# Will this change to a Trainium2 kernel pass its check?

The kernel runs 3 model parts in a row (mamba780, stable3, mt5d) on the 8 cores of one Trainium2 chip. It is written with Tile and Bass and kept as a source tree under src/, which a build step joins into one file. The check builds it, runs it in the instruction-level simulator with the race detector on, and compares the outputs with a reference. The source before the change passes.

## The change

~~~diff
--- a/src/mt5d/source.py
+++ b/src/mt5d/source.py
@@ -1,16 +1,11 @@
 from src.common.arena import BF16
 from src.mt5d import config as c
 class Source:
-    def __init__(self, g, p, tickets):
-        self.g, self.p, self.tickets, self.count, self.free, self.open = g, p, tickets, 0, {}, g.open
+    def __init__(self, g, p):
+        self.g, self.p, self.count, self.free = g, p, 0, {}
     def turn(self, engines):
         g, p = self.g, self.p
         nc, pe, act, dve = g.nc, g.pe, g.act, g.dve
-        if self.open is not g.open:
-            self.open, self.free, self.tickets = g.open, {}, ()
-        for ticket in self.tickets:
-            nc.tensor.wait_ge(*ticket)
-        self.tickets = ()
         for letter in engines:
             kt, side = self.count, self.count % 2
             ps = g.arena.bank(6 + side, BF16)[:, :c.MEM]
@@ -24,26 +19,26 @@
             self.free[side] = count.sem, count.up(copy(p.mt[:, kt, :], ps))
             self.count += 1
         g.finished(p.mem, p.mt, g.consts.ident, g.arena.pairs[3])
-def project(g, p, ready=()):
-    nc, pe, act, dve = g.nc, g.pe, g.act, g.dve
-    for ticket in ready:
-        nc.tensor.wait_ge(*ticket)
-    for half in range(2):
-        ps = g.arena.bank(6 + half)[:, :c.MEM // 2]
+    def keys(self, g, half):
+        p, nc, pe, act = self.p, g.nc, g.pe, g.act
+        ps = g.arena.bank(7)[:, :c.MEM // 2]
         cols = slice(c.MEM // 2 * half, c.MEM // 2 * (half + 1))
         for kt in range(c.KT):
             last = nc.tensor.matmul(ps, p.wck[:, kt, :], p.mt[:, kt, cols], start=kt == 0, stop=kt == c.KT - 1)
         done = pe.up(last)
         nc.scalar.wait_ge(pe.sem, done)
-        keys = act.up(nc.scalar.copy(p.ckt[:, cols], ps))
-    ps = g.arena.bank(7)[:, :c.MT * c.OWN].rearrange("p (m c) -> p m c", m=c.MT)
-    nc.tensor.wait_ge(act.sem, keys)
-    for m in range(c.MT):
-        for kt in range(c.KT):
-            last = nc.tensor.matmul(ps[:, m, :], p.mt[:, kt, 128 * m:128 * m + 128], p.wcv[:, kt, :], start=kt == 0, stop=kt == c.KT - 1)
-    done = pe.up(last)
-    nc.vector.wait_ge(pe.sem, done)
-    for i, cols in enumerate((slice(0, 64), slice(64, 96))):
-        dve.up(nc.vector.tensor_copy(p.cv[:, :, i, cols], ps[:, :, cols]))
-    g.finished(p.mt, p.wck, p.ckt, p.wcv, p.cv, g.arena.pairs[3])
+        self.kept = act.up(nc.scalar.copy(p.ckt[:, cols], ps))
+        g.finished(p.mt, p.wck, p.ckt, g.arena.pairs[3])
+    def values(self):
+        g, p = self.g, self.p
+        nc, pe, act = g.nc, g.pe, g.act
+        ps = g.arena.bank(7)[:, :c.MT * c.OWN].rearrange("p (m c) -> p m c", m=c.MT)
+        for m in range(c.MT):
+            for kt in range(c.KT):
+                last = nc.tensor.matmul(ps[:, m, :], p.mt[:, kt, 128 * m:128 * m + 128], p.wcv[:, kt, :], start=kt == 0, stop=kt == c.KT - 1)
+        done = pe.up(last)
+        nc.scalar.wait_ge(pe.sem, done)
+        for i, cols in enumerate((slice(0, 64), slice(64, 96))):
+            act.up(nc.scalar.copy(p.cv[:, :, i, cols], ps[:, :, cols]))
+        g.finished(p.mt, p.wcv, p.cv, g.arena.pairs[3])
 
--- a/src/schedule.py
+++ b/src/schedule.py
@@ -55,7 +55,7 @@
     with g.section("mamba out"):
         finish.finish(g, m)
     x.gather(m.y0[:], m.y[:], "R p c -> S p R c")
-    nc.scalar.dma_start(out=by_core(outs[0][:, :]), in_=m.y0[:])
+    nc.gpsimd.dma_start(out=by_core(outs[0][:, :]), in_=m.y0[:])
     with g.section("turn b"):
         turns.turn("ADADADADAD")
 def stable(g, m, s, t, at, x, ins, outs, turns):
@@ -70,6 +70,7 @@
         turns.turn("DADAD")
         project.project(g, s, at, range(2, 5))
         v_loads = s_load.cache(g, s.v[:5], ins["stable3_v_past"])
+        nc.sync.wait_ge(g.pe.sem, at.h_read)
         s_load.out_weights(g, s, ins, at, at.pid)
         nc.sync.wait_ge(*own)
         nc.sync.wait_ge(g.dve.sem, at.h)
@@ -82,13 +83,19 @@
         for n in range(sc.THIRDS):
             scores.scores(g, s, at, turns, n)
             softmax.softmax(g, s, at, n)
-        values.new_weights(g, s, at)
         for n in range(sc.THIRDS):
             values.values(g, s, at, v_loads, n)
+        values.new_weights(g, s, at)
         values.finish(g, s, at)
+        nc.sync.wait_ge(g.pe.sem, at.scored)
+        t_load.rows(g, ins, "mem", t.mem)
+        t_load.heads(g, ins, at.pid, ("w_ck", "w_cv"), (t.wck, t.wcv))
     x.gather(s.every[:, :32 * sc.B].rearrange("p (r h b) -> p r h b", r=8, h=sc.HEADS), s.mix[:], "R p h b -> S p R h b")
+    src = source.Source(g, t)
+    with g.section("source"):
+        prepare.prepare(g, t)
+        src.turn("ADADAD")
     with g.section("head out"):
-        prepare.prepare(g, t)
         out.out(g, s, s.y_head, s.x_head, s.wo_head, 2, sc.HEAD_OUT)
         nc.sync.wait_ge(g.pe.sem, g.pe.n)
         t_load.heads(g, ins, at.pid, ("w_q", "w_k", "w_v"), (t.wq, t.wk, t.wv))
@@ -96,27 +103,23 @@
     with g.section("rest out"):
         out.out(g, s, s.y_rest, s.x_rest, s.wo_rest, 4, sc.REST_OUT)
     x.gather(t.rests[:], s.y_rest[:], "R p c -> S p R c")
-    nc.scalar.dma_start(out=by_core(outs[1][:, :768]), in_=t.x[:])
-    nc.scalar.dma_start(out=by_core(outs[1][:, 768:1536]), in_=t.rests[:, :, :sc.MID_OUT])
-    nc.scalar.dma_start(out=by_core(outs[1][:, 1536:]), in_=t.rests[:, :, sc.MID_OUT:])
-def decoder(g, t, at, x, ins, outs):
+    return src
+def decoder(g, t, at, x, ins, outs, src):
     nc = g.nc
     every1, every2 = (e[:].rearrange("p (r t) -> p r t", r=8) for e in (t.every1, t.every2))
     with g.section("own attention"):
         t_norm.norm(g, t, at, t.x, 0)
         nc.sync.wait_ge(g.pe.sem, g.pe.n)
-        mem = t_load.rows(g, ins, "mem", t.mem)
         own_attention.projections(g, t, at)
-        src = source.Source(g, t, mem)
+        src.keys(g, 0)
         own_attention.scores(g, t, at)
+        src.keys(g, 1)
         own_attention.mix(g, t, at)
-        t_load.heads(g, ins, at.pid, ("w_ck", "w_cv"), (t.wck, t.wcv))
         t_load.out_weights(g, ins, "w_o", t.wo)
         t_load.heads(g, ins, at.pid, ("w_cq",), (t.wcq,))
     x.gather(every1, t.mix[:], "R p t -> S p R t")
-    with g.section("source"):
-        src.turn("ADADAD")
-        source.project(g, t, src.free.values())
+    with g.section("source values"):
+        src.values()
     with g.section("cross attention"):
         halves = add_out.add_out(g, t, at, t.every1, t.wo, t.x, t.x1)
         t_norm.norm(g, t, at, t.x1, 1, halves)
@@ -143,6 +146,9 @@
         forward.activate(g, t, at)
         forward.parts(g, t, at)
     x.deal(t.every3[:], t.parts[:], "R p S c -> S p R c")
+    nc.sync.dma_start(out=by_core(outs[1][:, :768]), in_=t.x[:])
+    nc.sync.dma_start(out=by_core(outs[1][:, 768:1536]), in_=t.rests[:, :, :sc.MID_OUT])
+    nc.sync.dma_start(out=by_core(outs[1][:, 1536:]), in_=t.rests[:, :, sc.MID_OUT:])
     with g.section("last"):
         forward.finish(g, t)
     x.gather(t.last[:], t.y[:], "R p c -> S p R c")
@@ -150,10 +156,9 @@
 def run(g, m, s, t, x, ins, outs):
     at = SimpleNamespace(pb={})
     m.g_o = g.vectors.add(ins["mamba780_g_o"])
-    s.gain, s.bias = (g.vectors.add(ins["stable3_" + name]) for name in ("g_a", "b_a"))
     t.gains = [g.vectors.add(ins["mt5d_" + name]) for name in ("g_a", "g_c", "g_m")]
     turns = keys.Keys(g, s)
     mamba(g, m, s, at, x, ins, outs, turns)
-    stable(g, m, s, t, at, x, ins, outs, turns)
-    decoder(g, t, at, x, ins, outs)
+    src = stable(g, m, s, t, at, x, ins, outs, turns)
+    decoder(g, t, at, x, ins, outs, src)
 
--- a/src/stable3/load.py
+++ b/src/stable3/load.py
@@ -3,16 +3,16 @@
 def vectors(p, ins):
     def get(name):
         return ins["stable3_" + name]
-    loads = []
+    loads = [(p.gb, p.gb[:, i, :], get(name).rearrange("(p k) -> p k", k=c.KT)) for i, name in enumerate(("g_a", "b_a"))]
     for i, name in enumerate(("cos", "sin")):
         for s in range(2):
             loads.append((p.turn, p.turn[:, i, c.ROT * s:c.ROT * (s + 1)], get(name)[0:1, :].to_broadcast([c.B, c.ROT])))
     return loads
 def projections(g, p, ins):
     for i, tile in enumerate(p.w):
-        rows = slice(128 * c.GROUP * i, 128 * c.GROUP * (i + 1))
         for j, name in enumerate(("w_q", "w_k", "w_v")):
-            g.stream.load(tile, tile[:, :, c.OWN * j:c.OWN * (j + 1)], ins["stable3_" + name][rows, :].rearrange("(k p) c -> p k c", p=128))
+            rows = ins["stable3_" + name].rearrange("(p k) c -> p k c", k=c.KT)[:, c.GROUP * i:c.GROUP * (i + 1), :]
+            g.stream.load(tile, tile[:, :, c.OWN * j:c.OWN * (j + 1)], rows)
 def cache(g, tiles, source, start=0):
     tickets = []
     for first in range(c.IN_TILE * start, c.IN_TILE * len(tiles), c.IN_LOAD):
--- a/src/stable3/norm.py
+++ b/src/stable3/norm.py
@@ -6,6 +6,7 @@
     nc, k, act, dve, pool = g.nc, g.consts, g.act, g.dve, g.pool
     x = y0[:].rearrange("p r c -> p (r c)")
     at.sin = pool.up(nc.gpsimd.tensor_scalar(p.turn[:, 1, :c.ROT], p.turn[:, 1, :c.ROT], -1.0, None, Alu.mult))
+    at.gain = pool.up(nc.gpsimd.tensor_copy(p.gain[:], p.gb[:]))
     sums = dve.up(nc.vector.tensor_reduce(p.sums[:], x.rearrange("p (i c) -> p i c", i=3), Axis.X, Alu.add))
     nc.vector.wait_ge(dve.sem, sums)
     mean = dve.up(nc.vector.scalar_tensor_tensor(p.sums[:], p.sums[:], 1.0, p.weights[:], Alu.mult, Alu.mult, accum_out=p.mean[:]))
@@ -18,26 +19,27 @@
     log = act.up(nc.scalar.activation(p.log[:], p.var[:], Act.Ln, scale=1.0 / c.D, bias=k.eps6[:]))
     nc.scalar.wait_ge(act.sem, log)
     at.rstd = act.up(nc.scalar.activation(p.rstd[:], p.log[:], Act.Exp, scale=-0.5))
-    g.finished(y0, p.sums, p.weights, p.mean, p.h, p.sq, p.var, p.log, p.rstd, p.turn, k.eps6)
+    g.finished(y0, p.sums, p.weights, p.mean, p.h, p.sq, p.var, p.log, p.rstd, p.turn, p.gain, p.gb, k.eps6)
 def norm(g, p, at, y0):
-    nc, k, pe, act, dve = g.nc, g.consts, g.pe, g.act, g.dve
+    nc, k, pe, act, dve, pool = g.nc, g.consts, g.pe, g.act, g.dve, g.pool
     x = y0[:].rearrange("p r c -> p (r c)")
     nc.vector.wait_ge(act.sem, at.rstd)
-    for third, bank in enumerate((0, 1, 5)):
-        cols = slice(512 * third, 512 * third + 512)
-        h = at.h = dve.up(nc.vector.tensor_scalar(p.h[:, cols], x[:, cols], p.mean[:], p.rstd[:], Alu.add, Alu.mult))
-        nc.tensor.wait_ge(dve.sem, h)
+    for out, cols in ((slice(0, c.INNER), slice(0, c.INNER)), (slice(c.INNER, c.D), slice(0, c.REPEAT))):
+        at.h = dve.up(nc.vector.tensor_scalar(p.h[:, out], x[:, cols], p.mean[:], p.rstd[:], Alu.add, Alu.mult))
+    nc.tensor.wait_ge(dve.sem, at.h)
+    nc.vector.wait_ge(pool.sem, at.gain)
+    nc.scalar.wait_ge(pool.sem, at.gain)
+    for bank, tiles in ((0, range(0, 7)), (1, range(7, 13)), (5, range(13, c.KT))):
         ps = g.arena.bank(bank, BF16)
-        for i in range(4):
-            turned = nc.tensor.transpose(ps[:, 128 * i:128 * i + 128], p.h[:, 512 * third + 128 * i:512 * third + 128 * i + 128], k.ident[:])
-        done = pe.up(turned)
-        engine = nc.scalar if bank == 1 else nc.vector
-        engine.wait_ge(pe.sem, done)
-        for kt in [*range(4 * third, 4 * third + 4), *range(4 * third + 12, min(4 * third + 16, c.KT))]:
-            src, gain, bias = ps[:, 128 * (kt % 12 % 4) + 32:128 * (kt % 12 % 4) + 128], p.gain[:, kt:kt + 1], p.bias[:, kt:kt + 1]
+        for i, kt in enumerate(tiles):
+            turned = nc.tensor.transpose(ps[:, 128 * i:128 * i + 128], p.h[:, kt::c.KT], k.ident[:])
+        at.h_read = pe.up(turned)
+        (nc.scalar if bank == 1 else nc.vector).wait_ge(pe.sem, at.h_read)
+        for i, kt in enumerate(tiles):
+            src, gain, bias = ps[:, 128 * i + 32:128 * i + 128], p.gain[:, 0, kt:kt + 1], p.gain[:, 1, kt:kt + 1]
             if bank == 1:
                 at.ht_act = act.up(nc.scalar.activation(p.ht[:, kt, :], src, Act.Identity, scale=gain, bias=bias))
             else:
                 at.ht_dve = dve.up(nc.vector.tensor_scalar(p.ht[:, kt, :], src, gain, bias, Alu.mult, Alu.add))
-    g.finished(y0, p.mean, p.h, p.rstd, g.vectors.columns, p.ht, k.ident, g.arena.pairs[0], g.arena.pairs[2])
+    g.finished(y0, p.mean, p.h, p.rstd, p.gain, p.ht, k.ident, g.arena.pairs[0], g.arena.pairs[2])
 
--- a/src/stable3/plan.py
+++ b/src/stable3/plan.py
@@ -11,10 +11,10 @@
         self.w = [third.take(f"s_w{i}", [128, c.GROUP, 3 * c.OWN], BF16) for i in range(c.KT // c.GROUP)]
         take(first, "wo_head", [c.HEAD, 32, c.HEAD_OUT], BF16)
         take(first, "wo_rest", [c.HEAD, 32, c.REST_OUT], BF16)
-        take(second, "h", [128, c.INNER], BF16)
+        take(r.first.again(), "h", [128, c.D], BF16)
         take(second, "every", [c.HEAD, 32 * c.B + 32], BF16)
         for name, shape, dtype in (
-            ("turn", [c.B, 2, 2 * c.ROT], BF16),
+            ("gb", [128, 2, c.KT], BF16), ("gain", [128, 2, c.KT], F32), ("turn", [c.B, 2, 2 * c.ROT], BF16),
             ("sums", [128, 3], F32), ("weights", [128, 3], F32), ("mean", [128, 1], F32), ("sq", [128, 2], F32), ("var", [128, 1], F32),
             ("log", [128, 1], F32), ("rstd", [128, 1], F32),
             ("ht", [128, c.KT, c.B], BF16), ("qk", [c.B, 2, c.HEADS, c.HEAD], F32), ("swap", [c.B, 2, c.HEADS, 2, c.ROT], F32),
--- a/src/stable3/scores.py
+++ b/src/stable3/scores.py
@@ -12,8 +12,8 @@
             last = nc.tensor.matmul(bank[:, col:col + 4 * count], flat[:, chunk:chunk + 128], p.qb[:, done:done + count, pair, :],
                                     start=(pair % 16, j) == (0, 0), stop=(pair % 16, j) == (15, 4), skip_group_check=True)
             done += count
-    scored = pe.up(last)
-    nc.vector.wait_ge(pe.sem, scored)
+    at.scored = pe.up(last)
+    nc.vector.wait_ge(pe.sem, at.scored)
     for h in range(c.HEADS):
         quad = slice(32 * h, 32 * h + 32)
         at.st = dve.up(nc.vector.transpose(p.st[quad, n, :], bank[quad, :].rearrange("p (b s h) -> p h s b", s=4, h=4)[:, h]))
~~~

## Review

The diff moves the source projections, the memory loads and the output stores, and splits project into keys and values. Starting from the hunks of src/schedule.py: in what order do the stable sections run, and what waits stand before the loads on the sync queue?

~~~text
$ cat -n src/schedule.py | sed -n '28,107p'
28	        at.late = g.stream.vectors("m_late", nc.sync, m_load.late(m, ins, at.pid))
29	        m_load.weights(g, m, ins, at, at.pid)
30	        at.rows = g.stream.vectors("rows", nc.sync, g.vectors.loads)
31	        g.stream.vectors("s_vectors", nc.sync, s_load.vectors(s, ins))
32	        s_load.cache(g, s.k, ins["stable3_k_past"])
33	        s_load.projections(g, s, ins)
34	        switch(g, LOG_EXP)
35	        at.ready = consts.build(g)
36	        at.cleared = links.clear(g, m)
37	        masks.masks(g, s, at)
38	        m_norm.norm(g, m, at)
39	        decay.steps(g, m, at)
40	        switch(g, EXP_TANH)
41	        conv.diagonals(g, m, at)
42	        at.pair = conv.conv(g, m, at, m.w_pair, at.w_pair, (3, 2), (4, 5))
43	        decay.fade(g, m, at)
44	        links.links(g, m, at)
45	        at.val = conv.conv(g, m, at, m.w_val, at.w_val, (0, 3), (6, 7))
46	        links.weighted(g, m, at)
47	        at.vectors = g.vectors.turn(g, at.rows, 2)
48	        gate.gate(g, m, at)
49	        mix.mix(g, m, at)
50	        mix.parts(g, m, at)
51	        switch(g, LOG_EXP)
52	    x.deal(m.every[:].bitcast(INT32), m.mine[:].bitcast(INT32), "R p S c -> S p R c")
53	    with g.section("turn a"):
54	        turns.turn("ADADADADAD")
55	    with g.section("mamba out"):
56	        finish.finish(g, m)
57	    x.gather(m.y0[:], m.y[:], "R p c -> S p R c")
58	    nc.scalar.dma_start(out=by_core(outs[0][:, :]), in_=m.y0[:])
59	    with g.section("turn b"):
60	        turns.turn("ADADADADAD")
61	def stable(g, m, s, t, at, x, ins, outs, turns):
62	    nc = g.nc
63	    with g.section("attention"):
64	        own = s_load.residual(g, s, m.y0, nc.gpsimd.partition_id())
65	        s_norm.stats(g, s, at, m.y0)
66	        turns.turn("DA")
67	        s_norm.norm(g, s, at, m.y0)
68	        turns.turn("ADA")
69	        project.project(g, s, at, range(0, 2))
70	        turns.turn("DADAD")
71	        project.project(g, s, at, range(2, 5))
72	        v_loads = s_load.cache(g, s.v[:5], ins["stable3_v_past"])
73	        s_load.out_weights(g, s, ins, at, at.pid)
74	        nc.sync.wait_ge(*own)
75	        nc.sync.wait_ge(g.dve.sem, at.h)
76	        v_loads += s_load.cache(g, s.v, ins["stable3_v_past"], 5)
77	        values.clear(g, s, at)
78	        project.keep_values(g, s, at)
79	        project.turn(g, s, at)
80	        queries.queries(g, s, at)
81	        softmax.new_scores(g, s, at)
82	        for n in range(sc.THIRDS):
83	            scores.scores(g, s, at, turns, n)
84	            softmax.softmax(g, s, at, n)
85	        values.new_weights(g, s, at)
86	        for n in range(sc.THIRDS):
87	            values.values(g, s, at, v_loads, n)
88	        values.finish(g, s, at)
89	    x.gather(s.every[:, :32 * sc.B].rearrange("p (r h b) -> p r h b", r=8, h=sc.HEADS), s.mix[:], "R p h b -> S p R h b")
90	    with g.section("head out"):
91	        prepare.prepare(g, t)
92	        out.out(g, s, s.y_head, s.x_head, s.wo_head, 2, sc.HEAD_OUT)
93	        nc.sync.wait_ge(g.pe.sem, g.pe.n)
94	        t_load.heads(g, ins, at.pid, ("w_q", "w_k", "w_v"), (t.wq, t.wk, t.wv))
95	    x.gather(t.x[:], s.y_head[:], "R p c -> S p R c")
96	    with g.section("rest out"):
97	        out.out(g, s, s.y_rest, s.x_rest, s.wo_rest, 4, sc.REST_OUT)
98	    x.gather(t.rests[:], s.y_rest[:], "R p c -> S p R c")
99	    nc.scalar.dma_start(out=by_core(outs[1][:, :768]), in_=t.x[:])
100	    nc.scalar.dma_start(out=by_core(outs[1][:, 768:1536]), in_=t.rests[:, :, :sc.MID_OUT])
101	    nc.scalar.dma_start(out=by_core(outs[1][:, 1536:]), in_=t.rests[:, :, sc.MID_OUT:])
102	def decoder(g, t, at, x, ins, outs):
103	    nc = g.nc
104	    every1, every2 = (e[:].rearrange("p (r t) -> p r t", r=8) for e in (t.every1, t.every2))
105	    with g.section("own attention"):
106	        t_norm.norm(g, t, at, t.x, 0)
107	        nc.sync.wait_ge(g.pe.sem, g.pe.n)
~~~

The section order is printed; the weights s_w load early, and the changed code loads t.mem, t.wck and t.wcv behind at.scored, inside the attention section. Hazards to settle: bytes of those tiles and of h, lost ticket waits, the pe counts, bank 7 and g.open. From the diff's take lines and arena names: where are the stable tiles placed?

~~~text
$ grep -rnE 'take\(|\.again\(|Plan\(|Region|\.skip\(|at\(|first =|second =|third =|\("(ht|gb|mem|mt|kt|wck|wcv|ckt|cv|w_c)",|KT|pairs' src
src/main.py:27:        m, s = MambaPlan(arena), StablePlan(arena)
src/main.py:28:        t = DecoderPlan(arena, s.spare)
src/stable3/norm.py:36:        for kt in [*range(4 * third, 4 * third + 4), *range(4 * third + 12, min(4 * third + 16, c.KT))]:
src/stable3/norm.py:42:    g.finished(y0, p.mean, p.h, p.rstd, g.vectors.columns, p.ht, k.ident, g.arena.pairs[0], g.arena.pairs[2])
src/stable3/queries.py:28:    g.finished(p.q, p.qt, p.shift, p.qb, k.ident, g.arena.pairs[0], g.arena.pairs[2])
src/stable3/config.py:4:KT = D // 128
src/stable3/values.py:21:    g.finished(p.p_spread, p.by_pair, p.p_new, p.by_head, p.new_diag, k.ident32, g.arena.pairs[0])
src/stable3/values.py:36:    g.finished(p.pb, *p.v[2 * n:2 * n + 2], g.arena.pairs[2])
src/stable3/values.py:46:    g.finished(p.v_new, p.new_diag, p.mix, g.arena.pairs[2])
src/stable3/project.py:13:                                    start=kt == 0, stop=kt == c.KT - 1)
src/stable3/project.py:15:    g.finished(p.ht, *p.w[groups.start:groups.stop], *g.arena.pairs[1:3])
src/stable3/project.py:20:    g.finished(p.v_new, g.arena.pairs[2])
src/stable3/project.py:23:    both = g.arena.pairs[1][:c.B].rearrange("p (s x) -> p s x", s=2)[:, :, :c.OWN].rearrange("p s (h e) -> p s h e", h=c.HEADS)
src/stable3/project.py:44:    g.finished(p.qk, p.turn, p.swap, p.q, p.product, p.s_new, p.s_spread, p.by_seq, g.arena.pairs[1])
src/stable3/plan.py:5:        def take(region, name, shape, dtype):
src/stable3/plan.py:6:            tensor = region.take("s_" + name, shape, dtype)
src/stable3/plan.py:8:        keys, values, first, second, third = (x.again() for x in (r.keys, r.values, r.first, r.second, r.third))
src/stable3/plan.py:9:        self.k = [keys.take(f"s_k{i}", [128, c.IN_TILE, c.ROW], BF16) for i in range(c.B // c.IN_TILE)]
src/stable3/plan.py:10:        self.v = [values.take(f"s_v{i}", [128, c.IN_TILE, c.ROW], BF16) for i in range(c.B // c.IN_TILE)]
src/stable3/plan.py:11:        self.w = [third.take(f"s_w{i}", [128, c.GROUP, 3 * c.OWN], BF16) for i in range(c.KT // c.GROUP)]
src/stable3/plan.py:12:        take(first, "wo_head", [c.HEAD, 32, c.HEAD_OUT], BF16)
src/stable3/plan.py:13:        take(first, "wo_rest", [c.HEAD, 32, c.REST_OUT], BF16)
src/stable3/plan.py:14:        take(second, "h", [128, c.INNER], BF16)
src/stable3/plan.py:15:        take(second, "every", [c.HEAD, 32 * c.B + 32], BF16)
src/stable3/plan.py:20:            ("ht", [128, c.KT, c.B], BF16), ("qk", [c.B, 2, c.HEADS, c.HEAD], F32), ("swap", [c.B, 2, c.HEADS, 2, c.ROT], F32),
src/stable3/plan.py:31:            take(r.rest, name, shape, dtype)
src/stable3/plan.py:32:        work = r.third.again()
src/stable3/plan.py:40:            take(work, name, shape, dtype)
src/stable3/scores.py:20:    g.finished(p.qb, p.st, *p.k[2 * n:2 * n + 2], g.arena.pairs[1 + n // 2])
src/stable3/softmax.py:12:    g.finished(p.s_spread, p.third, p.new, g.arena.pairs[0])
src/stable3/out.py:12:    g.finished(p.every, weights, y, x, g.arena.pairs[bank // 2])
src/stable3/keys.py:26:        g.finished(g.consts.ident, g.arena.pairs[3], *self.p.k[start:-(-self.count // c.TURNS)])
src/mamba780/mix.py:21:    g.finished(p.skip_diag, p.ut, p.vd, p.link, p.mg, p.m, p.m2, p.sg, p.sgo, g.arena.pairs[2])
src/mamba780/mix.py:41:    g.finished(p.w_o, p.mg, p.m2, p.mine, k.ones, *g.arena.pairs[:3])
src/mamba780/norm.py:12:            turned = nc.tensor.transpose(ps[:, 128 * i:128 * i + 128], p.x[:, 6 * half + i::c.KT], k.ident[:])
src/mamba780/norm.py:34:    g.finished(p.x, p.xt, p.g_a, p.junk, p.ssq, p.log, p.rstd, p.rdiag, p.rb, k.ident, k.ident32, k.ones32, k.eps5, *g.arena.pairs[:2])
src/mamba780/config.py:2:KT = D // 128
src/mamba780/decay.py:8:    for kt in range(c.KT):
src/mamba780/decay.py:9:        last = nc.tensor.matmul(ps, p.xt[:, kt, :], p.w_dt[:, kt, :], start=kt == 0, stop=kt == c.KT - 1)
src/mamba780/decay.py:27:    g.finished(p.xt, p.w_dt, p.z, p.z_abs, p.z_exp, p.z_log, p.dt, p.ea, p.adt, p.adt_up, p.rstd, p.dt_bias, p.a_log, k.upto32, g.arena.pairs[1])
(131 lines in all)
~~~

The diff's hunk of src/stable3/plan.py changes the placing of h. The source of that plan is needed whole: which tiles share the first, second and third areas with h?

~~~text
$ cat -n src/stable3/plan.py | sed -n '1,50p'
1	from src.common.arena import BF16, F32
2	from src.stable3 import config as c
3	class Plan:
4	    def __init__(self, r):
5	        def take(region, name, shape, dtype):
6	            tensor = region.take("s_" + name, shape, dtype)
7	            setattr(self, name, tensor)
8	        keys, values, first, second, third = (x.again() for x in (r.keys, r.values, r.first, r.second, r.third))
9	        self.k = [keys.take(f"s_k{i}", [128, c.IN_TILE, c.ROW], BF16) for i in range(c.B // c.IN_TILE)]
10	        self.v = [values.take(f"s_v{i}", [128, c.IN_TILE, c.ROW], BF16) for i in range(c.B // c.IN_TILE)]
11	        self.w = [third.take(f"s_w{i}", [128, c.GROUP, 3 * c.OWN], BF16) for i in range(c.KT // c.GROUP)]
12	        take(first, "wo_head", [c.HEAD, 32, c.HEAD_OUT], BF16)
13	        take(first, "wo_rest", [c.HEAD, 32, c.REST_OUT], BF16)
14	        take(second, "h", [128, c.INNER], BF16)
15	        take(second, "every", [c.HEAD, 32 * c.B + 32], BF16)
16	        for name, shape, dtype in (
17	            ("turn", [c.B, 2, 2 * c.ROT], BF16),
18	            ("sums", [128, 3], F32), ("weights", [128, 3], F32), ("mean", [128, 1], F32), ("sq", [128, 2], F32), ("var", [128, 1], F32),
19	            ("log", [128, 1], F32), ("rstd", [128, 1], F32),
20	            ("ht", [128, c.KT, c.B], BF16), ("qk", [c.B, 2, c.HEADS, c.HEAD], F32), ("swap", [c.B, 2, c.HEADS, 2, c.ROT], F32),
21	            ("q", [c.B, c.OWN], BF16), ("v_new", [c.B, c.OWN], BF16), ("s_new", [c.B, c.HEADS], F32),
22	            ("qt", [c.HEAD, c.HEADS, c.B], BF16), ("shift", [c.HEAD, 320], BF16),
23	            ("new", [128, c.THIRDS], F32), ("top", [128, c.THIRDS], F32), ("shift_by", [128, c.THIRDS], F32), ("total", [128, c.THIRDS], F32),
24	            ("p_new", [128, c.THIRDS], F32), ("inverse", [128, c.THIRDS], F32),
25	            ("by_seq", [c.B, 32], F32),
26	            ("third", [c.B, c.THIRDS], F32),
27	            ("by_pair", [128, 32], F32),
28	            ("by_head", [128, c.HEADS], F32),
29	            ("x_head", [c.B, c.HEAD_OUT], BF16), ("x_rest", [c.B, c.REST_OUT], BF16),
30	        ):
31	            take(r.rest, name, shape, dtype)
32	        work = r.third.again()
33	        for name, shape, dtype in (
34	            ("product", [c.B, c.HEADS, c.HEAD], F32), ("s_spread", [c.B, c.HEADS, 32], F32), ("qb", [128, 12, c.B // 2, c.HEADS], BF16),
35	            ("st", [128, c.THIRDS, c.PAST], F32), ("e", [128, c.THIRDS, c.PAST], BF16), ("p", [128, c.THIRDS, c.PAST], BF16),
36	            ("pb", [128, c.THIRDS, c.LOW, 32, c.HEADS], BF16), ("p_spread", [128, c.THIRDS, 32], F32),
37	            ("new_diag", [c.B, c.HEADS, c.B], BF16), ("mix", [c.HEAD, c.HEADS, c.B], BF16),
38	            ("y_head", [c.B, c.HEAD_OUT], BF16), ("y_rest", [c.B, c.REST_OUT], BF16),
39	        ):
40	            take(work, name, shape, dtype)
41	        self.spare = work
~~~

src/stable3/plan.py showed h moving from second to a fresh start of r.first, where wo_head begins, and s.spare handed on as the plan's work region. src/main.py lines 27 to 28 named arena for all plans. How do again, take, bank and pairs behave?

~~~text
$ cat -n src/common/arena.py | sed -n '1,75p'
1	from concourse import mybir
2	from src.common import memory
3	BF16, F32 = mybir.dt.bfloat16, mybir.dt.float32
4	BYTES = {BF16: 2, F32: 4}
5	class Region:
6	    def __init__(self, arena, start, end):
7	        self.arena, self.start, self.end, self.at = arena, start, end, start
8	    def again(self, skip=0):
9	        return Region(self.arena, self.start + skip, self.end)
10	    def take(self, name, shape, dtype, owner=None):
11	        count = BYTES[dtype]
12	        for n in shape[1:]:
13	            count *= n
14	        at = (self.at + 31) // 32 * 32
15	        assert at + count <= self.end, f"{name}: {at + count - self.end} bytes too many"
16	        self.at = at + count
17	        tensor = self.arena.nc.alloc_sbuf_tensor_at(name, list(shape), dtype, offset=self.arena.base + at)
18	        if owner is not None:
19	            owner.append(tensor)
20	        return tensor
21	class Arena:
22	    def __init__(self, nc, stack):
23	        self.nc = nc
24	        slab = stack.enter_context(nc.sbuf_tensor("arena", [128, memory.SIZE], mybir.dt.uint8))
25	        self.base = nc.lookup_mloc(slab).addr
26	        for name, (start, end) in memory.SPANS.items():
27	            setattr(self, name, Region(self, start, end))
28	        self.pairs = [nc.alloc_psum_tensor(f"pair{i}", [128, 1024], F32) for i in range(4)]
29	    def bank(self, i, dtype=F32):
30	        span = self.pairs[i // 2][:, 512 * (i % 2):512 * (i % 2) + 512]
31	        return span if dtype is F32 else span.bitcast(dtype)
~~~

The earlier grep named DecoderPlan(arena, s.spare) in src/main.py, while the diff loads t.mem, t.wck and t.wcv earlier than before. In src/mt5d/plan.py, which regions hold mem, mt, wck, wcv, ckt and cv?

~~~text
$ cat -n src/mt5d/plan.py | sed -n '1,60p'
1	from src.common.arena import BF16, F32
2	from src.mt5d import config as c
3	class Plan:
4	    def __init__(self, r, spare):
5	        def take(region, name, shape, dtype):
6	            setattr(self, name, region.take("t_" + name, shape, dtype))
7	        keys, values = r.keys.again(), r.values.again()
8	        for name, shape in (
9	            ("wq", [128, c.KT, c.QK]), ("wk", [128, c.KT, c.QK]), ("wv", [128, c.KT, c.OWN]), ("wo", [c.OWN, 8, c.D]),
10	            ("mem", [128, c.MT, c.D]), ("wck", [128, c.KT, c.QK]), ("wcv", [128, c.KT, c.OWN]), ("wcq", [128, c.KT, c.QK]),
11	            ("wco", [c.OWN, 8, c.D]), ("wg", [128, c.KT, c.HID]), ("wu", [128, c.KT, c.HID]), ("wd", [128, c.HT, c.D]),
12	            ("x", [c.T, 8, c.OWN]), ("every1", [c.OWN, 8 * c.T]), ("every2", [c.OWN, 8 * c.T]),
13	            ("every3", [c.T, 8, c.OWN]), ("last", [c.T, 8, c.OWN]), ("rests", [c.T, 8, 224]),
14	        ):
15	            take(keys, name, shape, BF16)
16	        for name, shape in (
17	            ("qt", [128, 2, c.T]),
18	            ("v", [c.T, 2, c.OWN]),
19	            ("cv", [128, c.MT, 2, c.OWN]),
20	            ("hide", [c.T, 2, c.T]),
21	        ):
22	            take(spare, name, shape, BF16)
23	        for name, shape, dtype in (
24	            ("junk", [c.T, c.D], BF16), ("ssq", [c.T, 1], F32), ("log", [c.T, 1], F32), ("rstd", [c.T, 1], F32), ("rdiag", [c.T, c.T], F32),
25	            ("rb", [128, c.T], F32), ("xt", [128, c.KT, c.T], BF16), ("kt", [128, c.T], BF16),
26	            ("top", [c.T, 2], F32), ("tops", [c.T, 4], F32), ("bias", [c.T, 2], F32), ("total", [c.T, 2], F32), ("totals", [c.T, 4], F32), ("inverse", [c.T, 2], F32),
27	            ("e", [c.T, 2, c.T], BF16), ("p", [c.T, 2, c.T], BF16), ("pt", [c.T, 2 * c.T], BF16), ("mix", [c.OWN, c.T], BF16),
28	            ("mt", [128, c.KT, c.MEM], BF16), ("ckt", [128, c.MEM], BF16), ("ce", [c.T, 2, c.MEM], BF16), ("cp", [c.T, 2, c.MEM], BF16),
29	            ("cpt", [128, 2, c.MT * c.T], BF16), ("cmix", [c.OWN, c.T], BF16),
30	            ("x1", [c.T, c.D], BF16), ("x2", [c.T, c.D], BF16), ("x2_own", [c.T, c.OWN], BF16),
31	            ("gate", [128, c.HT, c.T], F32), ("act", [128, c.HT, c.T], F32), ("up", [128, c.HT, c.T], F32), ("hid", [128, c.HT, c.T], BF16),
32	            ("parts", [c.T, 8, c.OWN], BF16), ("y", [c.T, c.OWN], BF16),
33	        ):
34	            take(values, name, shape, dtype)
~~~

src/mt5d/plan.py puts mem, wck and wcv in keys, mt and ckt in values, cv in spare. The diff places keys(0) after own_attention.projections and keys(1) after own_attention.scores. Which banks does own_attention use, and does the PE wait there for the ACT copies out of bank 7?

~~~text
$ cat -n src/mt5d/own_attention.py | sed -n '1,75p'
1	from concourse import mybir
2	from src.common.arena import BF16
3	from src.mt5d import config as c
4	from src.mt5d.norm import project, queries, spread
5	Act, Alu, Axis = mybir.ActivationFunctionType, mybir.AluOpType, mybir.AxisListType
6	def projections(g, p, at):
7	    nc, k, pe, act, dve = g.nc, g.consts, g.pe, g.act, g.dve
8	    q = project(g, p, at, p.wq, 3)
9	    keys = project(g, p, at, p.wk, 4)
10	    ps = g.arena.bank(5)[:c.T, :c.OWN]
11	    for kt in range(c.KT):
12	        last = nc.tensor.matmul(ps, p.xt[:, kt, :], p.wv[:, kt, :], start=kt == 0, stop=kt == c.KT - 1)
13	    v = pe.up(last)
14	    spread(g, p, at)
15	    queries(g, p, at, q, 3)
16	    nc.vector.wait_ge(pe.sem, keys)
17	    at.kt = dve.up(nc.vector.tensor_tensor(p.kt[:], g.arena.bank(4)[:, :c.T], p.rb[:], Alu.mult))
18	    nc.scalar.wait_ge(pe.sem, v)
19	    nc.scalar.wait_ge(act.sem, at.rstd)
20	    for i, cols in enumerate((slice(0, 64), slice(64, 96))):
21	        at.v = act.up(nc.scalar.activation(p.v[:, i, cols], ps[:, cols], Act.Copy, scale=p.rstd[:]))
22	    g.finished(p.wq, p.wk, p.wv, p.xt, p.qt, p.kt, p.v, p.rb, p.rstd, *g.arena.pairs[1:3])
23	def scores(g, p, at):
24	    nc, k, pe, act, dve = g.nc, g.consts, g.pe, g.act, g.dve
25	    ps = g.arena.bank(6)[:c.T, :2 * c.T].rearrange("p (i r) -> p i r", i=2)
26	    nc.tensor.matmul(ps, k.ident[:c.T, :c.T], p.hide[:], start=True, stop=False, skip_group_check=True)
27	    nc.tensor.wait_ge(dve.sem, at.kt)
28	    for i in range(2):
29	        last = nc.tensor.matmul(ps[:, i, :], p.qt[:, i, :], p.kt[:], start=False, stop=i == 1, skip_group_check=True)
30	    scored = pe.up(last)
31	    nc.vector.wait_ge(pe.sem, scored)
32	    top = dve.up(nc.vector.tensor_reduce(p.top[:], ps, Axis.X, Alu.max))
33	    nc.vector.wait_ge(dve.sem, top)
34	    bias = dve.up(nc.vector.tensor_scalar(p.bias[:], p.top[:], -c.SCALE, None, Alu.mult))
35	    nc.scalar.wait_ge(dve.sem, bias)
36	    for i in range(2):
37	        at.e = act.up(nc.scalar.activation(p.e[:, i, :], ps[:, i, :], Act.Exp, bias=p.bias[:, i:i + 1], scale=c.SCALE, accum_out=p.total[:, i:i + 1]))
38	    g.finished(p.hide, p.qt, p.kt, p.top, p.bias, p.e, p.total, k.ident, g.arena.pairs[3])
39	def mix(g, p, at):
40	    nc, k, pe, act, dve = g.nc, g.consts, g.pe, g.act, g.dve
41	    nc.vector.wait_ge(act.sem, at.e)
42	    inverse = dve.up(nc.vector.reciprocal(p.inverse[:], p.total[:]))
43	    nc.vector.wait_ge(dve.sem, inverse)
44	    pt = g.arena.bank(7, BF16)[:c.T, :2 * c.T]
45	    for i in range(2):
46	        scaled = dve.up(nc.vector.tensor_scalar(p.p[:, i, :], p.e[:, i, :], p.inverse[:, i:i + 1], None, Alu.mult))
47	        nc.tensor.wait_ge(dve.sem, scaled)
48	        last = nc.tensor.transpose(pt[:, c.T * i:c.T * i + c.T], p.p[:, i, :], k.ident[:c.T, :c.T])
49	    turned = pe.up(last)
50	    nc.vector.wait_ge(pe.sem, turned)
51	    copied = dve.up(nc.vector.tensor_copy(p.pt[:], pt))
52	    nc.tensor.wait_ge(dve.sem, copied)
53	    nc.tensor.wait_ge(act.sem, at.v)
54	    mix = g.arena.bank(3)[:c.OWN, :c.T]
55	    for i in range(2):
56	        last = nc.tensor.matmul(mix, p.v[:, i, :], p.pt[:, c.T * i:c.T * i + c.T], start=i == 0, stop=i == 1)
57	    mixed = pe.up(last)
58	    nc.vector.wait_ge(pe.sem, mixed)
59	    dve.up(nc.vector.tensor_copy(p.mix[:], mix))
60	    g.finished(p.e, p.total, p.inverse, p.p, p.pt, p.v, p.mix, k.ident, g.arena.pairs[1], g.arena.pairs[3])
~~~

In src/mt5d/own_attention.py the PE waits at line 27 on dve.sem alone, ahead of keys(1), and in mix line 48 writes bank 7, taken at line 44, after the wait of line 47 on scaled, which follows at.e. Neither wait names the keys copy. Where does the framework define g.finished, g.section and g.open?

~~~text
$ grep -rnE 'def (finished|section|up|open|wait|turn)\b|g\.open|self\.open|finished =|tile_critical|critical|nc = |class [A-Z]|allocate_semaphore|SPANS' src
src/main.py:23:    nc = tc.nc
src/stable3/project.py:21:def turn(g, p, at):
src/stable3/plan.py:3:class Plan:
src/stable3/keys.py:3:class Keys:
src/stable3/keys.py:5:        self.g, self.p, self.count, self.free, self.turned, self.open = g, p, 0, [None, None], {}, None
src/stable3/keys.py:6:    def turn(self, engines):
src/stable3/keys.py:9:        if self.open is not g.open:
src/stable3/keys.py:10:            self.open, self.free, self.turned = g.open, [None, None], {}
src/mamba780/plan.py:3:class Plan:
src/schedule.py:22:    nc = g.nc
src/schedule.py:62:    nc = g.nc
src/schedule.py:103:    nc = g.nc
src/common/section.py:1:class Count:
src/common/section.py:4:    def up(self, instruction):
src/common/section.py:8:class Program:
src/common/section.py:12:        self.open = None
src/common/section.py:13:    def section(self, name):
src/common/section.py:15:    def finished(self, *tensors):
src/common/section.py:18:                self.open.done.setdefault((count.sem, count.n), []).extend(t[:] for t in tensors)
src/common/section.py:19:class Section:
src/common/section.py:22:        self.guard = program.tc.tile_critical(name=name, done=self.done)
src/common/arena.py:5:class Region:
src/common/arena.py:21:class Arena:
src/common/arena.py:23:        self.nc = nc
src/common/arena.py:26:        for name, (start, end) in memory.SPANS.items():
src/common/stream.py:2:class Stream:
src/common/stream.py:4:        self.tc, self.nc = tc, tc.nc
src/common/consts.py:4:class Consts:
src/common/vectors.py:3:class Vectors:
src/common/vectors.py:14:    def turn(self, g, ticket, bank):
src/common/memory.py:2:SPANS = {
src/common/exchange.py:2:class Exchange:
src/mt5d/source.py:3:class Source:
src/mt5d/source.py:5:        self.g, self.p, self.tickets, self.count, self.free, self.open = g, p, tickets, 0, {}, g.open
src/mt5d/source.py:6:    def turn(self, engines):
src/mt5d/source.py:9:        if self.open is not g.open:
src/mt5d/source.py:10:            self.open, self.free, self.tickets = g.open, {}, ()
src/mt5d/plan.py:3:class Plan:
src/build.py:43:class Module:
~~~

The grep placed Count, Program and Section in src/common/section.py, with tile_critical taking a done map at line 22. What does up do to a semaphore, and can finished or the guard order the ACT copy of keys(0) before the PE write of keys(1) within one section?

~~~text
$ cat -n src/common/section.py | sed -n '1,50p'
1	class Count:
2	    def __init__(self, tc, name):
3	        self.sem, self.n = tc.alloc_semaphore(name), 0
4	    def up(self, instruction):
5	        instruction.then_inc(self.sem, 1)
6	        self.n += 1
7	        return self.n
8	class Program:
9	    def __init__(self, tc, arena, consts, vectors, stream):
10	        self.tc, self.nc, self.arena, self.consts, self.vectors, self.stream = tc, tc.nc, arena, consts, vectors, stream
11	        self.pe, self.act, self.dve, self.pool = (Count(tc, n) for n in ("pe", "act", "dve", "pool"))
12	        self.open = None
13	    def section(self, name):
14	        return Section(self, name)
15	    def finished(self, *tensors):
16	        for count in (self.pe, self.act, self.dve, self.pool):
17	            if count.n:
18	                self.open.done.setdefault((count.sem, count.n), []).extend(t[:] for t in tensors)
19	class Section:
20	    def __init__(self, program, name):
21	        self.program, self.done = program, {}
22	        self.guard = program.tc.tile_critical(name=name, done=self.done)
23	    def __enter__(self):
24	        p = self.program
25	        for count in (p.pe, p.act, p.dve, p.pool):
26	            count.n = 0
27	        p.open = self
28	        p.stream.enter(self.done)
29	        self.guard.__enter__()
30	        return self
31	    def __exit__(self, *error):
32	        self.program.open = None
33	        return self.guard.__exit__(*error)
~~~

The grep listed Source.turn in src/mt5d/source.py, of which the diff keeps the middle unprinted. With bank 7 reused by keys(0), keys(1), mix and values, does anything in the old file wait for the copy out before the next PE write?

~~~text
$ cat -n src/mt5d/source.py | sed -n '1,50p'
1	from src.common.arena import BF16
2	from src.mt5d import config as c
3	class Source:
4	    def __init__(self, g, p, tickets):
5	        self.g, self.p, self.tickets, self.count, self.free, self.open = g, p, tickets, 0, {}, g.open
6	    def turn(self, engines):
7	        g, p = self.g, self.p
8	        nc, pe, act, dve = g.nc, g.pe, g.act, g.dve
9	        if self.open is not g.open:
10	            self.open, self.free, self.tickets = g.open, {}, ()
11	        for ticket in self.tickets:
12	            nc.tensor.wait_ge(*ticket)
13	        self.tickets = ()
14	        for letter in engines:
15	            kt, side = self.count, self.count % 2
16	            ps = g.arena.bank(6 + side, BF16)[:, :c.MEM]
17	            if side in self.free:
18	                nc.tensor.wait_ge(*self.free[side])
19	            for m in range(c.MT):
20	                last = nc.tensor.transpose(ps[:, 128 * m:128 * m + 128], p.mem[:, m, 128 * kt:128 * kt + 128], g.consts.ident[:])
21	            done = pe.up(last)
22	            count, engine, copy = (act, nc.scalar, nc.scalar.copy) if letter == "A" else (dve, nc.vector, nc.vector.tensor_copy)
23	            engine.wait_ge(pe.sem, done)
24	            self.free[side] = count.sem, count.up(copy(p.mt[:, kt, :], ps))
25	            self.count += 1
26	        g.finished(p.mem, p.mt, g.consts.ident, g.arena.pairs[3])
27	def project(g, p, ready=()):
28	    nc, pe, act, dve = g.nc, g.pe, g.act, g.dve
29	    for ticket in ready:
30	        nc.tensor.wait_ge(*ticket)
31	    for half in range(2):
32	        ps = g.arena.bank(6 + half)[:, :c.MEM // 2]
33	        cols = slice(c.MEM // 2 * half, c.MEM // 2 * (half + 1))
34	        for kt in range(c.KT):
35	            last = nc.tensor.matmul(ps, p.wck[:, kt, :], p.mt[:, kt, cols], start=kt == 0, stop=kt == c.KT - 1)
36	        done = pe.up(last)
37	        nc.scalar.wait_ge(pe.sem, done)
38	        keys = act.up(nc.scalar.copy(p.ckt[:, cols], ps))
39	    ps = g.arena.bank(7)[:, :c.MT * c.OWN].rearrange("p (m c) -> p m c", m=c.MT)
40	    nc.tensor.wait_ge(act.sem, keys)
41	    for m in range(c.MT):
42	        for kt in range(c.KT):
43	            last = nc.tensor.matmul(ps[:, m, :], p.mt[:, kt, 128 * m:128 * m + 128], p.wcv[:, kt, :], start=kt == 0, stop=kt == c.KT - 1)
44	    done = pe.up(last)
45	    nc.vector.wait_ge(pe.sem, done)
46	    for i, cols in enumerate((slice(0, 64), slice(64, 96))):
47	        dve.up(nc.vector.tensor_copy(p.cv[:, :, i, cols], ps[:, :, cols]))
48	    g.finished(p.mt, p.wck, p.ckt, p.wcv, p.cv, g.arena.pairs[3])
~~~

The grep placed SPANS at line 2 of src/common/memory.py, and src/stable3/plan.py and src/mt5d/plan.py take from its regions by name. Which spans overlap: do keys, values, first, second, third or rest share bytes?

~~~text
$ cat -n src/common/memory.py | sed -n '1,20p'
1	SIZE = 211968
2	SPANS = {
3	    "keys": (0, 61440),
4	    "values": (61440, 122976),
5	    "first": (122976, 147552),
6	    "second": (147552, 156864),
7	    "third": (156864, 195264),
8	    "rest": (195264, 211968),
9	}
~~~

src/common/section.py shows up as a plain increment and finished as an entry in done, with no wait; src/mt5d/source.py held a wait on keys at line 40. SPANS are disjoint. Open: in src/mamba780/plan.py, which mamba tiles lie in first where h now starts?

~~~text
$ cat -n src/mamba780/plan.py | sed -n '1,60p'
1	from src.common.arena import BF16, F32
2	from src.mamba780 import config as c
3	class Plan:
4	    def __init__(self, r):
5	        self.tensors = []
6	        work = r.values.again()
7	        def take(region, name, shape, dtype):
8	            tensor = region.take("m_" + name, shape, dtype, self.tensors)
9	            setattr(self, name, tensor)
10	        first, second = r.first.again(), r.second.again()
11	        take(first, "w_pair", [128, c.KT, 256], BF16)
12	        take(first, "w_val", [128, c.KT, c.OWN], BF16)
13	        take(first, "w_z", [128, c.KT, c.OWN], BF16)
14	        take(second, "w_o", [128, c.TILES, c.D], BF16)
15	        for name, shape, dtype in (
16	            ("x", [128, c.D], BF16), ("x_own", [128, c.OUT], BF16), ("w_dt", [128, c.KT, c.HEADS], BF16),
17	            ("g_a", [128, c.KT], BF16), ("skip", [128, c.HEADS], BF16),
18	            ("dt_bias", [128, c.HEADS], BF16), ("a_log", [128, c.HEADS], BF16), ("taps", [c.TAPS, 5 * 128], BF16),
19	            ("xt", [128, c.KT, 128], BF16), ("junk", [128, c.D], BF16), ("ssq", [128, 1], F32), ("rstd", [128, 1], F32),
20	            ("log", [128, 1], F32), ("rdiag", [128, 128], F32), ("rb", [128, 128], F32),
21	            ("z", [128, c.HEADS], F32), ("z_abs", [128, c.HEADS], F32), ("z_exp", [128, c.HEADS], F32), ("z_log", [128, c.HEADS], F32),
22	            ("dt", [128, c.HEADS], F32), ("ea", [128, c.HEADS], F32), ("adt", [128, c.HEADS], F32),
23	            ("adt_up", [128, c.HEADS, 128], F32), ("fade", [128, c.HEADS, 128], BF16),
24	            ("taps_t", [128, 5 * c.TAPS], F32), ("tap_diag", [128, 5, c.TAPS, 128], BF16), ("skip_diag", [128, c.TILES, 128], BF16),
25	            ("wide", [128, 5, 3 + 128], BF16), ("tanh", [128, 5, 128], F32), ("ut", [128, 5, 128], BF16),
26	            ("gm", [128, 128], BF16), ("link", [128, c.HEADS, 128], BF16), ("vd", [128, c.HEADS, 128], BF16),
27	            ("gate", [128, c.TILES, 128], F32), ("gate_tanh", [128, c.TILES, 128], F32), ("sg", [128, c.TILES, 128], F32),
28	            ("sgo", [128, c.TILES, 128], F32), ("m", [128, c.TILES, 128], BF16), ("mg", [128, c.TILES, 128], BF16),
29	            ("m2", [128, c.TILES, 128], BF16), ("mine", [128, 8, c.PART], BF16),
30	            ("sq", [128, 1], F32), ("sq_log", [128, 1], F32), ("r2", [128, 1], F32), ("y", [128, c.OUT], BF16),
31	        ):
32	            take(work, name, shape, dtype)
33	        inbox = r.values.again(55040)
34	        take(inbox, "every", [128, 8, c.PART], BF16)
35	        take(inbox, "y0", [128, 8, c.OUT], BF16)
~~~

The unordered pair found so far is the ACT copy out of bank 7 in keys(0) against the PE matmuls of keys(1), with scores waiting at line 27 on dve.sem alone. From the race detector that the check switches on: does lib/concourse show it comparing accesses in PSUM across engines?

~~~text
$ grep -rnE '(race|Race).*(PSUM|psum|detect)|(PSUM|psum).*(race|Race)|detect_race|race_detect' lib/concourse
(library or docs, not printed)
~~~

The lib/concourse grep showed a parameter detect_race_conditions with the default True in bass.py at line 1412, but not whether the detection covers PSUM; src/mamba780/plan.py put w_pair in first and y0 in values. Open: the y0 store on gpsimd against s.v loads, room in rest, stream tickets. Closed: bytes of SPANS are disjoint. Does the unordered reuse of bank 7 make the check fail?

## Verdict

1. The change splits project into keys(0), keys(1) and values. The first two run around own_attention.scores in the section "own attention", both on bank 7.
2. Before, src/mt5d/source.py line 32 gave the halves banks 6 and 7, and line 40 made the PE wait for the ACT copy before bank 7 was reused. Now the ACT ticket goes to self.kept, and no line of the diff waits on it.
3. Between keys(0) and keys(1) the PE waits at src/mt5d/own_attention.py line 27 on dve.sem for at.kt. Line 17 issues at.kt before keys(0), so it does not cover the ACT copy. The PE write of keys(1) to bank 7 is unordered with that copy.
4. mix also writes bank 7 (lines 44 to 48). Its PE wait on scaled follows at.e, and ACT issues at.e (line 37) before the copy of keys(1). That pair is unordered too.
5. src/common/section.py lines 4 to 7 and 15 to 18 only increment and record; finished adds no wait within a section.
6. values runs in a later section, likely ordered by the done map of line 18.
7. h now lies over w_pair and under wo_head; the added wait on at.h_read guards the latter. The early t loads start at at.scored, after the last scores matmul.
8. The gpsimd store of y0, the room in rest and the dropped stream tickets stay open, weighed as lesser. Step 3 decides: a data race on bank 7.

Forecast: data race.

## The check

~~~text
tile_stack_mamba780_stable3_mt5d.py: 42 modules, 1461 lines
E   concourse.bass_interp.WorkerRaceCondition: Worker process crashed during simulation: 1 (exit code 1), 2 (exit code 1), 3 (exit code 1), 4 (exit code 1), 5 (exit code 1), 6 (exit code 1), 7 (exit code 1), 8 (exit code 1)
E   Worker 1 raised bass_rust.PsumBankConflict: PSUM bank conflict (core 0): PE WRITE(pair3) and the earlier Activation READ(pair3) both use PSUM bank 7, partitions 0-31, and nothing orders them: the earlier instruction is Activation instruction #78 and engine PE is only synchronized with Activation instructions through #75. Two engines may not access one 2048-byte PSUM bank within the same 32-partition quadrant at the same time, reads included and whether or not their bytes overlap (here partitions 0-127 on Activation and 0-127 on PE): the bank is one single-ported RAM per partition and the hardware does not arbitrate. On trn2 the NEFF runs to completion and NRT reports TRAINIUM_NC_ERROR_TYPE_PSUM_COLLISION (NRT_EXEC_COMPLETED_WITH_ERR, code 1004), a colliding read can return corrupted data and a colliding Activation or DVE write is mostly dropped; measured for every pairing of a PE write, an Activation read or write and a DVE read or write in one block, clean across quadrants and across banks. Order the two with a semaphore wait, or put them on different banks. (neuron-cc's schedul
E   Prior Instruction I-2389 : ACT TensorCopy wait:S[pe]>=88 out=[dt.bfloat16@timed_kernel/t_ckt_259_set:[[640, 128], [1, 320]]] in=[dt.float32@pair3_set+512:[[1024, 128], [1, 320]]]  update:S[act]++1 layer=timed_kernel
E   Current Instruction I-2401 :  PE Matmult out=[dt.float32@pair3_set+512:[[1024, 128], [1, 320]]] in=[dt.bfloat16@timed_kernel/t_mt_258_set+320:[[3840, 128], [1, 320]], dt.bfloat16@timed_kernel/t_wck_223_set:[[768, 128], [1, 128]]] start_tensor_calc=True stop_tensor_calc=False tile_size=(128, 128) tile_position=(0, 0)  layer=timed_kernel
E   Prior READ AP: PhysicalAccessPattern(ap=[[1024, 128], [1, 320]], offset=512, dtype=dt.float32, dynamic_ap_info=None, memref='pair3', memsetref='pair3_set', shape_register=None, bass_ap=None)
E   Current WRITE AP: PhysicalAccessPattern(ap=[[1024, 128], [1, 320]], offset=512, dtype=dt.float32, dynamic_ap_info=None, memref='pair3', memsetref='pair3_set', shape_register=None, bass_ap=None)
E   Prior Instruction Traceback:
E     File "test_sim_stack_mamba780_stable3_mt5d.py", line 1161, in test_tile_stack_mamba780_stable3_mt5d
E       _rtest()
E     File "test_sim_stack_mamba780_stable3_mt5d.py", line 867, in test_tile_stack_mamba780_stable3_mt5d
E       _ret = tile_stack_mamba780_stable3_mt5d_kernel(tc, ins, outs)
E     File "src/main.py:33, in tile_stack_mamba780_stable3_mt5d_kernel
E       schedule__run(g, m, s, t, common_exchange__Exchange(cc), ins, outs)
E     File "src/schedule.py:163, in schedule__run
E       schedule__decoder(g, t, at, x, ins, outs, src)
E     File "src/schedule.py:114, in schedule__decoder
E       src.keys(g, 0)
E     File "src/mt5d/source.py:30, in keys
E       self.kept = act.up(nc.scalar.copy(p.ckt[:, cols], ps))
E   Current Instruction Traceback:
E     File "test_sim_stack_mamba780_stable3_mt5d.py", line 1161, in test_tile_stack_mamba780_stable3_mt5d
E       _rtest()
E     File "test_sim_stack_mamba780_stable3_mt5d.py", line 867, in test_tile_stack_mamba780_stable3_mt5d
E       _ret = tile_stack_mamba780_stable3_mt5d_kernel(tc, ins, outs)
E     File "src/main.py:33, in tile_stack_mamba780_stable3_mt5d_kernel
E       schedule__run(g, m, s, t, common_exchange__Exchange(cc), ins, outs)
E     File "src/schedule.py:163, in schedule__run
E       schedule__decoder(g, t, at, x, ins, outs, src)
E     File "src/schedule.py:116, in schedule__decoder
E       src.keys(g, 1)
E     File "src/mt5d/source.py:27, in keys
E       last = nc.tensor.matmul(ps, p.wck[:, kt, :], p.mt[:, kt, cols], start=kt == 0, stop=kt == mt5d_config__KT - 1)
E   (The other workers' errors are in this exception's `raised`, and on stderr.)
1 failed
~~~

## Finding the cause

The output showed the forecast pair firing: ACT copy at src/mt5d/source.py line 30 in keys(0) against the PE matmul at line 27 in keys(1), bank 7, ordered only through Activation #75. From bank 7 in that message: which other lines of src/mt5d use a bank?

~~~text
$ grep -rnE 'bank\(|\.kept|own_attention\.|src\.(keys|values|turn)' src/mt5d
src/mt5d/norm.py:16:        ps = g.arena.bank(half, BF16)[:, :3 * c.T]
src/mt5d/norm.py:32:    ps = g.arena.bank(2)[:, :c.T]
src/mt5d/norm.py:43:    ps = g.arena.bank(bank)[:, :c.T]
src/mt5d/norm.py:51:    ps = g.arena.bank(bank)[:, :c.T]
src/mt5d/add_out.py:8:        nc.tensor.matmul(g.arena.bank(4 + half)[:c.T, :c.HALF], k.ident[:c.T, :c.T], flat[:, cols], start=True, stop=False)
src/mt5d/add_out.py:13:        ps = g.arena.bank(4 + half)[:c.T, :c.HALF]
src/mt5d/source.py:11:            ps = g.arena.bank(6 + side, BF16)[:, :c.MEM]
src/mt5d/source.py:24:        ps = g.arena.bank(7)[:, :c.MEM // 2]
src/mt5d/source.py:30:        self.kept = act.up(nc.scalar.copy(p.ckt[:, cols], ps))
src/mt5d/source.py:35:        ps = g.arena.bank(7)[:, :c.MT * c.OWN].rearrange("p (m c) -> p m c", m=c.MT)
src/mt5d/own_attention.py:10:    ps = g.arena.bank(5)[:c.T, :c.OWN]
src/mt5d/own_attention.py:17:    at.kt = dve.up(nc.vector.tensor_tensor(p.kt[:], g.arena.bank(4)[:, :c.T], p.rb[:], Alu.mult))
src/mt5d/own_attention.py:25:    ps = g.arena.bank(6)[:c.T, :2 * c.T].rearrange("p (i r) -> p i r", i=2)
src/mt5d/own_attention.py:44:    pt = g.arena.bank(7, BF16)[:c.T, :2 * c.T]
src/mt5d/own_attention.py:54:    mix = g.arena.bank(3)[:c.OWN, :c.T]
src/mt5d/forward.py:9:        ps = g.arena.bank(bank)[:, :c.HT * c.T]
src/mt5d/forward.py:19:        ps = g.arena.bank(bank)[:, :c.HT * c.T].rearrange("p (m t) -> p m t", m=c.HT)
src/mt5d/forward.py:33:        ps = g.arena.bank(4 + half)[:c.T, :c.HALF]
src/mt5d/forward.py:43:    ps = g.arena.bank(0)[:c.T, :c.OWN]
src/mt5d/cross_attention.py:12:            last = nc.tensor.matmul(g.arena.bank(4 + 2 * i + j)[:c.T, :cols.stop - cols.start], p.qt[:, i, :], p.ckt[:, cols], start=True, stop=True)
src/mt5d/cross_attention.py:22:            tops = dve.up(nc.vector.tensor_reduce(p.tops[:, 2 * i + j:2 * i + j + 1], g.arena.bank(4 + 2 * i + j)[:c.T, :cols.stop - cols.start], Axis.X, Alu.max))
src/mt5d/cross_attention.py:27:            e = act.up(nc.scalar.activation(p.ce[:, i, cols], g.arena.bank(4 + 2 * i + j)[:c.T, :cols.stop - cols.start], Act.Exp,
src/mt5d/cross_attention.py:43:        pt = g.arena.bank(i, BF16)[:, :c.MT * c.T]
src/mt5d/cross_attention.py:51:    out = g.arena.bank(3)[:c.OWN, :c.T]
~~~

The message named src/schedule.py lines 114 and 116 as the calls of keys. Around those lines, what stands between keys(1), own_attention.mix and the section of values, and where can a wait for the second copy be set?

~~~text
$ cat -n src/schedule.py | sed -n '104,130p'
104	        out.out(g, s, s.y_rest, s.x_rest, s.wo_rest, 4, sc.REST_OUT)
105	    x.gather(t.rests[:], s.y_rest[:], "R p c -> S p R c")
106	    return src
107	def decoder(g, t, at, x, ins, outs, src):
108	    nc = g.nc
109	    every1, every2 = (e[:].rearrange("p (r t) -> p r t", r=8) for e in (t.every1, t.every2))
110	    with g.section("own attention"):
111	        t_norm.norm(g, t, at, t.x, 0)
112	        nc.sync.wait_ge(g.pe.sem, g.pe.n)
113	        own_attention.projections(g, t, at)
114	        src.keys(g, 0)
115	        own_attention.scores(g, t, at)
116	        src.keys(g, 1)
117	        own_attention.mix(g, t, at)
118	        t_load.out_weights(g, ins, "w_o", t.wo)
119	        t_load.heads(g, ins, at.pid, ("w_cq",), (t.wcq,))
120	    x.gather(every1, t.mix[:], "R p t -> S p R t")
121	    with g.section("source values"):
122	        src.values()
123	    with g.section("cross attention"):
124	        halves = add_out.add_out(g, t, at, t.every1, t.wo, t.x, t.x1)
125	        t_norm.norm(g, t, at, t.x1, 1, halves)
126	        nc.sync.wait_ge(g.pe.sem, g.pe.n)
127	        t_load.out_weights(g, ins, "w_co", t.wco)
128	        for name, tile in (("w_gate", t.wg), ("w_up", t.wu), ("w_down", t.wd)):
129	            t_load.rows(g, ins, name, tile)
130	        q = t_norm.project(g, t, at, t.wcq, 3)
~~~

The lines showed bank 7 used in own attention by src/mt5d/source.py line 24 and src/mt5d/own_attention.py line 44, with src/schedule.py lines 116 and 117 adjacent; only self.kept at line 30 holds the ticket, unread in the mt5d grep. Do two PE waits on that ticket, before keys(1) and before mix, cure the conflict?

PsumBankConflict on bank 7: the PE matmul at src/mt5d/source.py line 27, called by src.keys(g, 1) at src/schedule.py line 116, follows the ACT copy at line 30, called by src.keys(g, 0) at line 114, with nothing between them that orders the two; the PE is synchronized with Activation through #75, the copy is #78. In between, own_attention.scores makes the PE wait on at.kt, a DVE ticket from before keys(0). The change replaced bank(6 + half) by bank(7) for both halves and stored the copy's ticket in self.kept, on which nothing in the change waits. The transposes of own_attention.mix into bank 7 (line 44) have the same gap after the copy of keys(1): their wait leads to at.e, which ACT issues before that copy.

~~~diff
--- a/src/mt5d/source.py
+++ b/src/mt5d/source.py
@@ -22,6 +22,8 @@
     def keys(self, g, half):
         p, nc, pe, act = self.p, g.nc, g.pe, g.act
         ps = g.arena.bank(7)[:, :c.MEM // 2]
+        if half:
+            nc.tensor.wait_ge(act.sem, self.kept)
         cols = slice(c.MEM // 2 * half, c.MEM // 2 * (half + 1))
         for kt in range(c.KT):
             last = nc.tensor.matmul(ps, p.wck[:, kt, :], p.mt[:, kt, cols], start=kt == 0, stop=kt == c.KT - 1)
--- a/src/schedule.py
+++ b/src/schedule.py
@@ -114,6 +114,7 @@
         src.keys(g, 0)
         own_attention.scores(g, t, at)
         src.keys(g, 1)
+        nc.tensor.wait_ge(g.act.sem, src.kept)
         own_attention.mix(g, t, at)
         t_load.out_weights(g, ins, "w_o", t.wo)
         t_load.heads(g, ins, at.pid, ("w_cq",), (t.wcq,))
~~~

The check likely passes. Both bank 7 rewrites in the own attention section then follow the ACT copies, and no cycle arises, since each copy waits on PE matmuls that stand ahead of the new wait. A further fault in the source values or later sections would be a separate cause.

~~~text
tile_stack_mamba780_stable3_mt5d.py: 42 modules, 1464 lines
Relative error of output 0 in the simulator: 3.768e-03
Relative error of output 1 in the simulator: 4.821e-03
Relative error of output 2 in the simulator: 7.801e-03
1 passed
~~~

The fix was run again with one part left out at a time (lines of the changed kernel):
- src/mt5d/source.py:25: needed; without it: E   concourse.bass_interp.WorkerRaceCondition: Worker process crashed during simulation: 1 (exit code 1), 2 (exit code 1), 3 (exit code 1), 4 (exit code 1), 5 (exit code 1), 7 (exit code 1), 8 (exit c
- src/schedule.py:117: needed; without it: E   concourse.bass_interp.WorkerRaceCondition: Worker process crashed during simulation: 1 (exit code 1), 2 (exit code 1), 3 (exit code 1), 4 (exit code 1), 5 (exit code 1), 6 (exit code 1), 7 (exit c

## Why

The change puts both halves of the keys projection on bank 7 in src/mt5d/source.py and leaves the ticket of the ACT copy into p.ckt in self.kept, on which nothing in the change waits. Between keys(0) and keys(1), own_attention.scores makes the PE wait on dve.sem for at.kt, a ticket from before keys(0). The run stopped with PsumBankConflict: the PE write of keys(1) against the ACT read of keys(0). The transposes of mix into bank 7 had a like gap after keys(1). With two PE waits on act.sem for self.kept the check passed; leaving out either one brought WorkerRaceCondition back, though both outputs are cut before they name a bank.

In these runs, PE rewrites of bank 7 after a copy into p.ckt in the same section failed without a PE wait covering that copy, and held with one on its act.sem ticket.

Read before the verdict: src/schedule.py:28-107, src/stable3/plan.py:1-50, src/common/arena.py:1-75, src/mt5d/plan.py:1-60, src/mt5d/own_attention.py:1-75, src/common/section.py:1-50, src/mt5d/source.py:1-50, src/common/memory.py:1-20, src/mamba780/plan.py:1-60.
